# Will this change to a Trainium2 kernel pass its check?

The kernel runs 4 model parts in a row (lintf, samvit, mingru, tinystar) on the 8 cores of one Trainium2 chip. It is written with Tile and Bass and kept as a source tree under src/, which a build step joins into one file. The check builds it, runs it in the instruction-level simulator with the race detector on, and compares the outputs with a reference. The source before the change passes.

## The change

~~~diff
--- a/src/lintf/attend.py
+++ b/src/lintf/attend.py
@@ -3,6 +3,7 @@
 from src.common.mm import bias_row, chain, rows_by
 from src.common.norm import centred, statistics
 from src.common.turn import bf16, scaled, turn
+from src.common.warm import spin
 from src.lintf import config as C
 ALL = slice(0, 512)
 def norm(p):
@@ -41,6 +42,7 @@
         m = (lane if h == 7 else lane.quiet).matmul(out[lo : lo + 64, h // 2, :], t("l.k")[:, h * 64 : h * 64 + 64], t("l.v")[:, h, :], start=True, stop=True)
     return p.dve.after(m).tensor_copy(t("l.mine"), out)
 def stage(p):
+    spin(p, 6, 5, p.ident_ready)
     hT = norm(p)
     kv = keys_values(p, hT)
     share(p, kv)
--- a/src/lintf/mix.py
+++ b/src/lintf/mix.py
@@ -2,6 +2,7 @@
 from src.common.isa import ALU
 from src.common.mm import bias_col, bias_row, chain, cols_by, rows_by
 from src.common.turn import bf16, turn
+from src.common.warm import spin
 from src.lintf import config as C
 ALL = slice(0, 512)
 RESIDUAL = 7
@@ -43,6 +44,7 @@
 def stage(p):
     q = queries(p)
     residual(p)
+    spin(p, 4, 12)
     state = summed(p)
     p.stream.through("s.own", after=state)
     mT = ratio(p, q, state)
--- a/src/lintf/mlp.py
+++ b/src/lintf/mlp.py
@@ -3,6 +3,7 @@
 from src.common.mm import bias_row, chain
 from src.common.norm import centred, statistics
 from src.common.turn import bf16, scaled, turn
+from src.common.warm import spin
 from src.lintf import config as C
 from src.lintf.mix import ALL, RESIDUAL
 def norm(p, x1):
@@ -23,6 +24,7 @@
 def stage(p, x1):
     t, bank = p.t, p.bank[RESIDUAL]
     p.act.engine.preload_act_table(FN.Gelu_apprx_tanh)
+    spin(p, 4, 7)
     h2 = norm(p, x1)
     hid = up_gelu(p, t("l.hid"), t("l.h2T"), t("l.up"), t("l.cols"), C.BIAS_UP, (0, 1, 2, 3), h2, [p.stream.mark("l.up1", "l.up2", "l.up3")] * 4)
     steps = [(t("l.hid")[:, j, :], t("l.down")[:, j, :], hid[j], p.stream.mark(f"l.down{j // 8}")) for j in range(16)]
--- a/src/mingru/mlp.py
+++ b/src/mingru/mlp.py
@@ -2,6 +2,7 @@
 from src.common.mm import bias_row, chain, rows_by
 from src.common.norm import mean_square
 from src.common.turn import bf16, turn
+from src.common.warm import spin
 from src.mingru import config as C
 ALL = slice(0, 512)
 RESIDUAL = 7
@@ -10,11 +11,13 @@
     return p.bank[RESIDUAL].ap[: C.ROWS, :]
 def early(p):
     t = p.t
+    spin(p, 1, 6)
     chain(p, residual(p), [(t("m.order"), t("m.y1")[:, 0:512]), bias_row(p, t("m.rows"), 0, ALL, C.ROWS)], part="first")
 def stage(p):
     t, rows = p.t, C.ROWS
     x1 = chain(p, residual(p), rows_by(t("m.gT"), t("m.wo"), ALL), part="next")
     p.stream.through("t.wv", after=x1)
+    spin(p, 1, 6)
     root = t("root")[:, 0:1]
     m = mean_square(p, residual(p), t("m.xn2"), t("root")[:, 1:2], root, C.EPS, x1)
     xn = p.dve.after(m).scalar_tensor_tensor(t("m.xn2"), residual(p), root[:rows, :], t("m.gm"), ALU.mult, ALU.mult)
--- a/src/mingru/scan.py
+++ b/src/mingru/scan.py
@@ -4,6 +4,7 @@
 from src.mingru import config as C
 def prepare(p):
     t = p.t
+    p.act.engine.preload_act_table(FN.Silu)
     m = consts.columns(p, t("m.vec"), t("m.cols")[:, 0:2], 7, None, p.act)
     p.pool.after(m).tensor_scalar(t("m.cols")[:, 2:3], t("m.cols")[:, 1:2], C.SHIFT, 0.5, ALU.add, ALU.mult)
 def stage(p):
--- a/src/samvit/attend.py
+++ b/src/samvit/attend.py
@@ -4,14 +4,17 @@
 from src.common.mm import bias_row, chain, cols_by, rows_by
 from src.common.norm import centred, statistics
 from src.common.turn import bf16, scaled, turn
+from src.common.warm import spin
 from src.samvit import config as C
 EVEN, ODD = 5, 6
 def prepare(p):
     t = p.t
+    p.act.engine.preload_act_table(FN.Exp)
     p.cols_s = consts.columns(p, t("s.vec"), t("s.cols"), 7, None, p.act)
-    p.pool.tensor_scalar(t("s.half")[:2, :], t("s.rows")[:2, :], 0.5, None, ALU.mult)
+    p.dve.tensor_scalar(t("s.half")[:2, :], t("s.rows")[:2, :], 0.5, None, ALU.mult)
     for par, b in enumerate((EVEN, ODD)):
         chain(p, p.bank[b].ap[:, 0:384], [(t("flip"), t("s.hank")[:, par::2, :])], part="first")
+    spin(p, 4, 12)
 def norm(p, side):
     t, cols = p.t, p.t("s.cols")
     x = t("s.x").rearrange("p a f -> p (a f)")
--- a/src/samvit/mlp.py
+++ b/src/samvit/mlp.py
@@ -3,6 +3,7 @@
 from src.common.mm import bias_row, chain
 from src.common.norm import centred, statistics
 from src.common.turn import bf16, scaled, turn
+from src.common.warm import spin
 from src.samvit import config as C
 RESIDUAL, PARTIAL = 1, 2
 def halves(p, pair):
@@ -38,8 +39,11 @@
     return marks, xh
 def stage(p):
     t = p.t
+    p.act.engine.preload_act_table(FN.Gelu_apprx_tanh)
+    spin(p, 4, 10)
     x1 = projected(p)
-    p.stream.through("t.vn", after=x1)
+    p.stream.through("t.kn", after=x1)
+    spin(p, 4, 7)
     h2, xh = norm(p, x1)
     hid = up_gelu(p, t("s.hid"), t("s.h2T"), t("s.up"), t("s.cols"), C.BIAS_UP, (0, 1, 6, 7), h2, [None] * 3)
     for c, out in enumerate(halves(p, PARTIAL)):
--- a/src/schedule.py
+++ b/src/schedule.py
@@ -80,6 +80,8 @@
         x.gather(t("t.h2s"), t("t.h2T").rearrange("p k r -> p (k r)"))
         x.gather(p.gathered["y2"], t("m.y2"))
         outputs.by_fours(p, p.outs[1], p.gathered["y1"], 0, 16, 0)
+        outputs.by_fours(p, p.outs[2], p.gathered["y2"], 7, 3, 0)
+        outputs.by_fours(p, p.outs[2], p.gathered["y2"], 0, 7, 3)
         with p.section("t_mlp"):
             t_mlp.stage(p)
         x.scatter(t("t.shares"), t("t.part"), "R p (S c) -> S p R c")
@@ -87,6 +89,4 @@
             t_total.stage(p)
         x.gather(t("t.all"), t("t.y"))
         nc.sync.dma_start(out=p.outs[3], in_=t("t.all").rearrange("p s c -> p (s c)"))
-        outputs.by_fours(p, p.outs[2], p.gathered["y2"], 7, 3, 0)
-        outputs.by_fours(p, p.outs[2], p.gathered["y2"], 0, 7, 3)
 
--- a/src/tinystar/attend.py
+++ b/src/tinystar/attend.py
@@ -13,14 +13,14 @@
             last = s == 3 and half == 1
             m = (lane if last else lane.quiet).matmul(pair[out, half, 0:384], t("t.qq")[lo : lo + 64, b, :], t("t.kT")[lo : lo + 64, b, :, :].rearrange("p i n -> p (i n)"), start=True, stop=True)
     return m
-def softmax(p, g, m):
+def highest(p, g, m):
+    return p.dve.after(m).tensor_reduce(p.t("t.top")[:, g : g + 1], p.pairs[1 + g][:, :, 0:384], XY, ALU.max, negate=True)
+def raised(p, g, top):
     t, pair = p.t, p.pairs[1 + g]
-    top = p.dve.after(m).tensor_reduce(t("t.top")[:, g : g + 1], pair[:, :, 0:384], XY, ALU.max, negate=True)
     for half, n in enumerate(SIZES):
         m = p.act.after(top, p.zeros).activation(t("t.pr")[:, g, half, 0:n], pair[:, half, 0:n], FN.Exp, bias=t("t.top")[:, g : g + 1], accum_out=t("t.tot")[:, g, half : half + 1])
     p.bank[2 + 2 * g].free = p.bank[3 + 2 * g].free = m
-    d = p.dve.after(m).tensor_reduce(t("t.inv")[:, g : g + 1], t("t.tot")[:, g, :], X, ALU.add)
-    return m, p.dve.after(d).reciprocal(t("t.inv")[:, g : g + 1], t("t.inv")[:, g : g + 1])
+    return m
 def weights(p, g, m):
     t, bank = p.t, p.bank[g % 2]
     dst = bf16(bank)[:, 0:768].rearrange("p (j r) -> p j r", j=6)
@@ -28,8 +28,7 @@
         lane = p.pe.after(m, bank.free)
         a = (j // 2) * 128
         k = (lane if j == 5 else lane.quiet).transpose(dst[:, j, :], t("t.pr")[:, g, j % 2, a : a + 128], t("ident"))
-    out = t("t.prT")[:, g, :, :]
-    bank.free = p.act.after(k).copy(out, dst) if g == 2 else p.dve.after(k).tensor_copy(out, dst)
+    bank.free = p.dve.after(k).tensor_copy(t("t.prT")[:, g, :, :], dst)
     return bank.free
 def values(p, g, m, v):
     t, out = p.t, p.bank[MIX].ap[:, 64 * g : 64 * g + 64]
@@ -56,13 +55,12 @@
     bank.free = d
     return d
 def stage(p, q, k, v):
-    raw = [scores(p, g, q, k) for g in range(C.GROUPS)]
-    marks, inv = [], []
-    for g in range(C.GROUPS):
-        m, i = softmax(p, g, raw[g])
-        inv.append(i)
-        marks.append(weights(p, g, m))
-    for g in range(C.GROUPS):
-        m = values(p, g, marks[g], v)
-    return collected(p, m, inv)
+    groups = range(C.GROUPS)
+    raw = [scores(p, g, q, k) for g in groups]
+    tops = [highest(p, g, raw[g]) for g in groups]
+    marks = [raised(p, g, tops[g]) for g in groups]
+    for g in groups:
+        m = values(p, g, weights(p, g, marks[g]), v)
+    d = p.dve.after(marks[-1]).tensor_reduce(p.t("t.inv"), p.t("t.tot"), X, ALU.add)
+    return collected(p, m, p.dve.after(d).reciprocal(p.t("t.inv"), p.t("t.inv")))
 
--- a/src/tinystar/config.py
+++ b/src/tinystar/config.py
@@ -2,7 +2,6 @@
 SCALE = 0.125
 SEQS = 12
 TOTAL = 96
-BLOCKS = 6
 GROUPS, PER_GROUP, PAD = 3, 4, 32
 GAIN_A, BIAS_A, BIAS_Q, GAIN_M, BIAS_M, BIAS_UP = 0, 6, 12, 18, 24, 30
 ROW_O, ROW_DOWN, ROW_K, ROW_V = range(4)
--- a/src/tinystar/loads.py
+++ b/src/tinystar/loads.py
@@ -9,8 +9,9 @@
     for m in range(3):
         mine = src[m, bass.ds(core, 1), :, :, :].rearrange("s j n e -> (s j) n e")
         rows = slice(4 * m, 4 * m + 4)
-        loads.append((tile[:, rows, 0:5, :], mine[:, 0:640, :].rearrange("j (p t) e -> p j t e", t=5)))
-        loads.append((tile[:64, rows, 5, :], mine[:, 640:704, :].rearrange("j p e -> p j e")))
+        for part, first, deep in ((tile[0:64, rows, :, :], 0, 6), (tile[64:128, rows, 0:5, :], 384, 5)):
+            keys = mine[:, first : first + 64 * deep, :].rearrange("j (p t) e -> p j t e", t=deep)
+            loads.append((part, keys))
     return loads
 def selection():
     out = np.zeros((8, 12, 96), np.float32)
--- a/src/tinystar/mlp.py
+++ b/src/tinystar/mlp.py
@@ -22,6 +22,7 @@
     xn = centred(p, t("t.xn"), row, t("mean"), t("root")[:, 0:1], root)
     m, src = turned(p, t("t.xn"), range(6), 1, xn)
     h2 = affine(p, t("t.h2T"), src, C.GAIN_M, C.BIAS_M, m)
+    p.act.engine.preload_act_table(FN.Gelu_apprx_tanh)
     p.act.after(xn).copy(t("t.x1"), row)
     return h2
 def stage(p):
--- a/src/tinystar/query.py
+++ b/src/tinystar/query.py
@@ -1,5 +1,5 @@
 from src.common import consts
-from src.common.isa import ALU, F32
+from src.common.isa import ALU, FN
 from src.common.mm import bias_col, bias_row, chain, cols_by, rows_by
 from src.common.norm import centred, statistics
 from src.common.turn import bf16
@@ -12,7 +12,8 @@
     pool.tensor_copy(t("t.swap")[:, 0:64], t("ident")[:, 64:128])
     pool.tensor_copy(t("t.swap")[:, 64:128], t("ident")[:, 0:64])
     pool.tensor_copy(t("t.sel"), t("t.pick"))
-    pool.tensor_scalar(t("t.eighth"), t("t.rows")[0:2, :], 0.125, None, ALU.mult)
+    p.dve.tensor_scalar(t("t.eighth"), t("t.rows")[0:2, :], 0.125, None, ALU.mult)
+    p.act.engine.preload_act_table(FN.Exp)
     p.zeros = [pool.memset(t("t.qq"), 0.0), pool.memset(t("t.pr")[:, :, 1, 320:384], 0.0)]
 def affine(p, out, src, gain, bias, mark):
     cols, shape = p.t("t.cols"), [128, 6, B]
@@ -44,8 +45,9 @@
     marks = []
     for lo, even, odd in ((0, t("t.qT"), swapped), (64, swapped, t("t.qT"))):
         for first, src in ((0, even), (6, odd)):
-            marks.append(p.dve.after(s, p.zeros).tensor_copy(t("t.qq")[lo : lo + 64, :, first : first + 6], src[lo : lo + 64, :, :].rearrange("p k r -> p r k")))
-    p.bank[0].free = marks[-1]
+            dst, part = t("t.qq")[lo : lo + 64, :, first : first + 6], src[lo : lo + 64, :, :].rearrange("p k r -> p r k")
+            marks.append(p.act.after(s, p.zeros).copy(dst, part) if src is swapped else p.dve.after(s, p.zeros).tensor_copy(dst, part))
+    p.bank[0].free = marks
     return marks, new_entries(p, hT)
 def new_entries(p, hT):
     t, rows = p.t, p.t("t.rows")
~~~

## Review

The diff adds calls of spin from src.common.warm in six files, moves output copies in src/schedule.py and splits the key loads in src/tinystar/loads.py. Where is spin defined, who calls it already, and which lines name through and ident_ready?

~~~text
$ grep -rnE 'spin|ident_ready|\.through\(|zeros|preload_act_table|by_fours|BLOCKS|t\.kn|t\.vn' src
src/tinystar/query.py:16:    p.zeros = [pool.memset(t("t.qq"), 0.0), pool.memset(t("t.pr")[:, :, 1, 320:384], 0.0)]
src/tinystar/query.py:47:            marks.append(p.dve.after(s, p.zeros).tensor_copy(t("t.qq")[lo : lo + 64, :, first : first + 6], src[lo : lo + 64, :, :].rearrange("p k r -> p r k")))
src/tinystar/query.py:57:    v = p.act.after(v).copy(t("t.vnew"), vb.ap[:B, 0:64])
src/tinystar/query.py:59:    return k, p.stream.move(t("t.vn")[64:65, :, 5, :], t("t.vnew"), v)
src/tinystar/config.py:5:BLOCKS = 6
src/tinystar/plan.py:15:        ("t.kn", (128, 12, 6, 64), BF16),
src/tinystar/plan.py:16:        ("t.vn", (128, 12, 6, 64), BF16),
src/tinystar/plan.py:35:        ("t.vnew", (12, 64), BF16),
src/tinystar/loads.py:16:    out = np.zeros((8, 12, 96), np.float32)
src/tinystar/loads.py:36:        Batch("t.kn", cache(p, core, "k", t("t.kn"))),
src/tinystar/loads.py:37:        Batch("t.vn", cache(p, core, "v", t("t.vn"))),
src/tinystar/attend.py:20:        m = p.act.after(top, p.zeros).activation(t("t.pr")[:, g, half, 0:n], pair[:, half, 0:n], FN.Exp, bias=t("t.top")[:, g : g + 1], accum_out=t("t.tot")[:, g, half : half + 1])
src/tinystar/attend.py:42:            r = (lane if last else lane.quiet).matmul(out[rows, :], t("t.prT")[:n, g, j, rows], t("t.vn")[:n, b, j, :], start=j == 0, stop=j == 5)
src/tinystar/keys.py:9:            src = t("t.kn")[:, b, 2 * i : 2 * i + 2, :].rearrange("p j e -> p (j e)")
src/tinystar/keys.py:15:    return p.dve.tensor_copy(t("t.kn")[64:128, :, 5, :], t("t.kn")[0:64, :, 5, :])
src/samvit/mlp.py:42:    p.stream.through("t.vn", after=x1)
src/samvit/attend.py:19:    p.stream.through("s.down0", after=m)
src/schedule.py:40:            p.stream.through("l.up0")
src/schedule.py:74:            p.stream.through("t.down")
src/schedule.py:82:        outputs.by_fours(p, p.outs[1], p.gathered["y1"], 0, 16, 0)
src/schedule.py:90:        outputs.by_fours(p, p.outs[2], p.gathered["y2"], 7, 3, 0)
src/schedule.py:91:        outputs.by_fours(p, p.outs[2], p.gathered["y2"], 0, 7, 3)
src/common/warm.py:1:def spin(p, bank, count, after=None):
src/common/outputs.py:3:def by_fours(p, out, gathered, first, count, at):
src/common/consts.py:15:    p.ident_ready = pool.after(a).affine_select(ident, ident, [[-1, 128]], ALU.not_equal, 1.0, base=0, channel_multiplier=1)
src/common/consts.py:30:    m = p.pe.after(ready, p.ident_ready, p.bank[bank].free).transpose(dst, stack, p.t("ident")[:rows, :rows])
src/mingru/mlp.py:17:    p.stream.through("t.wv", after=x1)
src/mingru/scan.py:15:    p.stream.through("m.up", after=mf)
src/lintf/mix.py:47:    p.stream.through("s.own", after=state)
src/lintf/mlp.py:25:    p.act.engine.preload_act_table(FN.Gelu_apprx_tanh)
src/lintf/attend.py:27:    biases = [p.ident_ready, p.stream.mark("l.rows")]
~~~

The grep shows spin defined at src/common/warm.py:1, with no caller before the change; through is called at seven places and p.zeros is read by the activation of src/tinystar/attend.py:20. What does spin write, with which waits, and how does it touch a bank's free mark?

~~~text
$ cat -n src/common/warm.py | sed -n '1,30p'
1	def spin(p, bank, count, after=None):
2	    ident = p.t("ident")
3	    wide = ident.rearrange("p (a n) -> p a n", a=1).to_broadcast([128, 4, 128])
4	    out = p.bank[bank].ap.rearrange("p (a n) -> p a n", a=4)
5	    for i in range(count):
6	        lane = p.pe.after(after, p.bank[bank].free)
7	        m = (lane if i == count - 1 else lane.quiet).matmul(out, ident, wide, start=True, stop=True)
8	    return m
~~~

The grep shows through called in src/schedule.py at lines 40 and 74, and the output copies at lines 82, 90 and 91. In which order do the stages run, and which tiles and gathers lie between lines 20 and 80?

~~~text
$ cat -n src/schedule.py | sed -n '1,80p'
1	from contextlib import ExitStack
2	from src.common import consts, exchange, outputs, slots
3	from src.common.program import Program
4	from src.lintf import attend as l_attend
5	from src.lintf import loads as l_loads
6	from src.lintf import mix as l_mix
7	from src.lintf import mlp as l_mlp
8	from src.lintf import plan as l_plan
9	from src.mingru import loads as m_loads
10	from src.mingru import mlp as m_mlp
11	from src.mingru import plan as m_plan
12	from src.mingru import scan as m_scan
13	from src.mingru import windows as m_windows
14	from src.samvit import attend as s_attend
15	from src.samvit import loads as s_loads
16	from src.samvit import mlp as s_mlp
17	from src.samvit import plan as s_plan
18	from src.samvit import scores as s_scores
19	from src.tinystar import attend as t_attend
20	from src.tinystar import keys as t_keys
21	from src.tinystar import loads as t_loads
22	from src.tinystar import mlp as t_mlp
23	from src.tinystar import plan as t_plan
24	from src.tinystar import query as t_query
25	from src.tinystar import total as t_total
26	PLAN = [*consts.PLAN, *slots.PLAN, *l_plan.PLAN, *s_plan.PLAN, *m_plan.PLAN, *t_plan.PLAN]
27	def fill(p, core):
28	    m_own, m_late = m_loads.batches(p)
29	    t_own, t_first, t_late = t_loads.batches(p, core)
30	    for batches in (l_loads.batches(p), s_loads.batches(p, core), m_own, t_own, m_late, t_first, t_late):
31	        p.stream.add(batches)
32	def run(tc, ins, outs):
33	    with ExitStack() as stack, tc.manual_schedule():
34	        p = Program(tc, ins, outs, PLAN, stack)
35	        t, nc = p.t, p.nc
36	        fill(p, nc.sync.partition_id())
37	        side = nc.vector.snap(nc.vector.partition_id() // 4)
38	        x = stack.enter_context(exchange.opened(p, slots.SENDS, slots.shared(p)))
39	        with p.section("l_attend"):
40	            p.stream.through("l.up0")
41	            consts.make(p)
42	            l_attend.stage(p)
43	        x.gather(t("l.states"), t("l.mine").rearrange("p j f -> p (j f)"))
44	        with p.section("l_mlp"):
45	            x1 = l_mix.stage(p)
46	            y = l_mlp.stage(p, x1)
47	            exchange.swap(p, "rows", t("l.pair")[:, 0, :], t("l.pair")[:, 1, :], y)
48	        x.gather(p.gathered["y0"], t("l.pair")[:, 1, :])
49	        with p.section("s_attend"):
50	            s_attend.prepare(p)
51	            qk, v = s_attend.stage(p, side)
52	            mT = s_scores.stage(p, qk, v)
53	            exchange.swap(p, "heads", t("s.other"), t("s.mT").rearrange("p j r -> p (j r)"), mT)
54	        with p.section("s_mlp"):
55	            m_windows.prepare(p)
56	            s_mlp.early(p)
57	            s_mlp.stage(p)
58	        x.scatter(t("s.halves"), t("s.part"), "R (m S j) c -> S (R m j) c", m=4, j=4)
59	        with p.section("m_scan"):
60	            m_scan.prepare(p)
61	            t_keys.turn(p, range(0, 6), (4, 5), t_keys.double(p))
62	            m_windows.stage(p)
63	        x.gather(t("m.pieces"), t("m.piece").rearrange("p k r -> p (k r)"))
64	        outputs.by_rank(p, p.outs[0], p.gathered["y0"])
65	        x.gather(p.gathered["y1"], t("m.y1"))
66	        with p.section("m_gates"):
67	            t_keys.turn(p, range(6, 12), (0, 1))
68	            m_scan.stage(p)
69	        x.scatter(t("m.gT"), t("m.g"))
70	        with p.section("m_mlp"):
71	            m_mlp.early(p)
72	            m_mlp.stage(p)
73	        with p.section("t_attend"):
74	            p.stream.through("t.down")
75	            t_query.prepare(p)
76	            q, kv = t_query.stage(p)
77	            mT = t_attend.stage(p, q, *kv)
78	            t_mlp.early(p)
79	            t_mlp.project(p, mT)
80	        x.gather(t("t.h2s"), t("t.h2T").rearrange("p k r -> p (k r)"))
~~~

src/common/warm.py lines 6 and 7 make spin wait on the given mark and the bank's free mark and write the whole bank, without setting free; src/schedule.py lines 39 to 79 give the stage order up to the section t_attend. What does Program, imported at schedule.py line 3, give to p.pe and bank?

~~~text
$ cat -n src/common/program.py | sed -n '1,70p'
1	from contextlib import contextmanager
2	from src.common.arena import Arena
3	from src.common.lanes import EPOCH, Lane
4	from src.common.stream import Stream
5	class Bank:
6	    def __init__(self, ap):
7	        self.ap, self.free = ap, None
8	class Program:
9	    def __init__(self, tc, ins, outs, plan, stack):
10	        self.tc, self.nc = tc, tc.nc
11	        nc = tc.nc
12	        self.ins = {k: v[tuple(slice(None) for _ in v.shape)] for k, v in ins.items()}
13	        self.outs = [v[:, :] for v in outs]
14	        engines = dict(pe=nc.tensor, act=nc.scalar, dve=nc.vector, pool=nc.gpsimd)
15	        self.lanes = {k: Lane(k, e, tc.alloc_semaphore("lane_" + k)) for k, e in engines.items()}
16	        self.pe, self.act, self.dve, self.pool = (self.lanes[k] for k in engines)
17	        self.arena = Arena(tc, plan, stack)
18	        self.pairs = self.arena.pairs
19	        self.bank = [Bank(self.pairs[i // 2][:, i % 2, :]) for i in range(8)]
20	        self.stream = Stream(self)
21	    def t(self, name):
22	        return self.arena.ap(name)
23	    @contextmanager
24	    def section(self, name):
25	        done = {}
26	        EPOCH[0] += 1
27	        with self.tc.tile_critical(name=name, done=done):
28	            for lane in self.lanes.values():
29	                lane.begin()
30	            for bank in self.bank:
31	                bank.free = None
32	            self.stream.begin()
33	            self.finished, self.foreign = {}, []
34	            yield
35	            self.stream.finish(done)
36	            for sem, count, ap in self.foreign:
37	                done.setdefault((sem, count), []).append(whole(ap))
38	            for lane in self.lanes.values():
39	                assert lane.covered, f"{name}: the last instructions of {lane.name} raise nothing"
40	                if lane.count:
41	                    late = [whole(a) for n, a in lane.touched.items() if n not in self.finished]
42	                    done.setdefault((lane.sem, lane.count), []).extend(late)
43	            for tensor, mark in self.finished.values():
44	                done.setdefault((mark.sem, mark.count), []).append(tensor)
45	    def finish(self, ap, mark):
46	        self.finished[ap.tensor.name] = (whole(ap), mark)
47	def whole(ap):
48	    t = ap.tensor
49	    return t[tuple(slice(None) for _ in t.shape)]
~~~

The diff changes the argument of p.stream.through in src/samvit/mlp.py from t.vn to t.kn. What does through issue, what does its after mark guard, and what do mark and move return for a batch that has not been issued yet?

~~~text
$ cat -n src/common/stream.py | sed -n '1,60p'
1	from src.common.lanes import Mark
2	RING = 24
3	class Batch:
4	    def __init__(self, name, loads, queue="sync"):
5	        self.name, self.loads, self.queue = name, loads, queue
6	class Stream:
7	    def __init__(self, program):
8	        self.nc = program.nc
9	        self.ring = [program.tc.alloc_semaphore(f"load{i}") for i in range(RING)]
10	        self.order, self.issued = [], 0
11	        self.begin()
12	    def begin(self):
13	        self.count, self.live, self.done = [0] * RING, {}, []
14	    def add(self, batches):
15	        self.order += batches
16	    def through(self, name, after=None):
17	        if after is not None:
18	            self.nc.sync.wait_ge(after.sem, after.count)
19	        while True:
20	            batch = self.order.pop(0)
21	            self.issue(batch)
22	            if batch.name == name:
23	                return
24	    def issue(self, batch):
25	        slot = self.issued % RING
26	        self.issued += 1
27	        engine = getattr(self.nc, batch.queue)
28	        if self.count[slot]:
29	            engine.wait_ge(self.ring[slot], self.count[slot])
30	        for dst, src in batch.loads:
31	            engine.dma_start(out=dst, in_=src).then_inc(self.ring[slot], 16)
32	        self.count[slot] += 16 * len(batch.loads)
33	        mark = self.live[batch.name] = Mark(self.ring[slot], self.count[slot])
34	        self.done += [(mark, dst) for dst, _ in batch.loads]
35	        return mark
36	    def move(self, dst, src, ready):
37	        self.nc.sync.wait_ge(ready.sem, ready.count)
38	        mark = self.issue(Batch("move", [(dst, src)]))
39	        self.done.append((mark, src))
40	        return mark
41	    def mark(self, *names):
42	        return [self.live.get(n) for n in names]
43	    def finish(self, done):
44	        for mark, ap in self.done:
45	            t = ap.tensor
46	            done.setdefault((mark.sem, mark.count), []).append(t[tuple(slice(None) for _ in t.shape)])
~~~

src/common/program.py lines 30 and 31 reset every free mark at a section's start, and stream.py lines 19 to 23 issue batches up to the named one, with marks live inside one section. Which batches stand between t.kn and t.vn, and where does the new key split place the rows?

~~~text
$ cat -n src/tinystar/loads.py | sed -n '1,60p'
1	import numpy as np
2	from concourse import bass
3	from src.common.consts import vector_loads
4	from src.common.stream import Batch
5	from src.tinystar import config as C
6	def cache(p, core, name, tile):
7	    src = p.ins[f"tinystar_{name}_past"].rearrange("(m s j) o n e -> m s j (o n) e", m=3, s=8)
8	    loads = []
9	    for m in range(3):
10	        mine = src[m, bass.ds(core, 1), :, :, :].rearrange("s j n e -> (s j) n e")
11	        rows = slice(4 * m, 4 * m + 4)
12	        loads.append((tile[:, rows, 0:5, :], mine[:, 0:640, :].rearrange("j (p t) e -> p j t e", t=5)))
13	        loads.append((tile[:64, rows, 5, :], mine[:, 640:704, :].rearrange("j p e -> p j e")))
14	    return loads
15	def selection():
16	    out = np.zeros((8, 12, 96), np.float32)
17	    for r in range(8):
18	        for i in range(12):
19	            out[r, i, 32 * (i // 4) + 4 * r + i % 4] = 1
20	    return out
21	def batches(p, core):
22	    i, t = (lambda n: p.ins["tinystar_" + n]), p.t
23	    tiled = lambda src: src.rearrange("(k p) n -> p k n", p=128)
24	    w = lambda name, src: Batch("t." + name, [(t("t." + name), tiled(i(src)))])
25	    row = lambda n: i(n).rearrange("(a n) -> a n", a=1)
26	    table = p.nc.inline_tensor(selection(), name="row_selection")
27	    own = [
28	        Batch("t.vec", vector_loads([i(n) for n in C.VECTORS], t("t.vec")) + [
29	            (t("t.rows")[0:1, :], row("b_o")),
30	            (t("t.rows")[1:2, :], row("b_down")),
31	            (t("t.rows")[2:3, 0:64], row("b_k")),
32	            (t("t.rows")[2:3, 64:128], row("b_k")),
33	            (t("t.rows")[3:4, 0:64], row("b_v")),
34	            (t("t.pick"), table[bass.ds(core, 1), :, :].rearrange("a i n -> (a i) n")),
35	        ]),
36	        Batch("t.kn", cache(p, core, "k", t("t.kn"))),
37	        Batch("t.vn", cache(p, core, "v", t("t.vn"))),
38	    ]
39	    first = [w("wq", "w_q"), Batch("t.wk", [(t("t.wk")[:, :, a, :], tiled(i("w_k"))) for a in range(2)]), w("wv", "w_v")]
40	    return own, first, [w("wo", "w_o"), w("up", "w_up"), w("down", "w_down")]
~~~

program.py line 19 builds banks from the pairs of the Arena imported at line 2, and spin writes banks 6, 4 and 1 in the changed stages. Which lines in src use a bank, name a pair, or set a free mark, so that live data in those banks can be told?

~~~text
$ grep -rnE 'bank\[|\.free|pairs|^RESIDUAL|^EVEN|^MIX|banks' src
src/tinystar/query.py:22:    dst = bf16(p.bank[bank])[:, 0 : 6 * B]
src/tinystar/query.py:24:        lane = p.pe.after(mark, p.bank[bank].free)
src/tinystar/query.py:34:    p.bank[0].free = hT
src/tinystar/query.py:35:    q, qb = None, p.bank[1]
src/tinystar/query.py:42:    s = chain(p, p.bank[0].ap[:, 0 : 6 * B], [(t("t.swap"), t("t.qT").rearrange("p k r -> p (k r)"))], [q, p.bank[0].free])
src/tinystar/query.py:43:    swapped = p.bank[0].ap[:, 0 : 6 * B].rearrange("p (k r) -> p k r", k=6)
src/tinystar/query.py:48:    p.bank[0].free = marks[-1]
src/tinystar/query.py:52:    kb, vb = p.bank[2], p.bank[3]
src/tinystar/query.py:58:    kb.free = vb.free = v
src/tinystar/mlp.py:9:def banks(p, rows):
src/tinystar/mlp.py:10:    return [p.pairs[PAIR][:rows, 0, :], p.pairs[PAIR][:rows, 1, 0:256]]
src/tinystar/mlp.py:13:    for c, out in enumerate(banks(p, B)):
src/tinystar/mlp.py:15:        chain(p, out, steps, [p.bank[4].free, p.bank[5].free], part="first")
src/tinystar/mlp.py:18:    for c, out in enumerate(banks(p, B)):
src/tinystar/mlp.py:20:    row = p.pairs[PAIR][:B, :, :].rearrange("p a f -> p (a f)")[:, 0:768]
src/tinystar/mlp.py:31:    for c, out in enumerate(banks(p, C.TOTAL)):
src/tinystar/attend.py:5:MIX = 2
src/tinystar/attend.py:7:    t, pair = p.t, p.pairs[1 + g]
src/tinystar/attend.py:12:            lane = p.pe.after(q, k, p.bank[2 + 2 * g].free, p.bank[3 + 2 * g].free)
src/tinystar/attend.py:17:    t, pair = p.t, p.pairs[1 + g]
src/tinystar/attend.py:21:    p.bank[2 + 2 * g].free = p.bank[3 + 2 * g].free = m
src/tinystar/attend.py:25:    t, bank = p.t, p.bank[g % 2]
src/tinystar/attend.py:28:        lane = p.pe.after(m, bank.free)
src/tinystar/attend.py:32:    bank.free = p.act.after(k).copy(out, dst) if g == 2 else p.dve.after(k).tensor_copy(out, dst)
src/tinystar/attend.py:33:    return bank.free
src/tinystar/attend.py:35:    t, out = p.t, p.bank[MIX].ap[:, 64 * g : 64 * g + 64]
src/tinystar/attend.py:40:            lane = p.pe.after(m, v if j == 5 else None, p.bank[MIX].free)
src/tinystar/attend.py:45:    t, bank = p.t, p.bank[0]
src/tinystar/attend.py:46:    src = p.bank[MIX].ap[:, 0:192].rearrange("p (g e) -> p g e", g=3)
src/tinystar/attend.py:48:    p.bank[MIX].free = d
src/tinystar/attend.py:51:        lane = p.pe.after(d, bank.free)
src/tinystar/attend.py:56:    bank.free = d
src/tinystar/keys.py:2:def turn(p, seqs, banks, ready=None):
src/tinystar/keys.py:5:        bank = p.bank[banks[n % len(banks)]]
src/tinystar/keys.py:8:            lane = p.pe.after(ready, bank.free)
src/tinystar/keys.py:12:        bank.free = p.dve.after(m).tensor_copy(out, dst) if n % 2 else p.act.after(m).copy(out, dst)
src/samvit/mlp.py:7:RESIDUAL, PARTIAL = 1, 2
src/samvit/mlp.py:9:    return [p.pairs[pair][:, 0, :], p.pairs[pair][:, 1, 0:256]]
src/samvit/mlp.py:25:    row = p.pairs[RESIDUAL][:, :, :].rearrange("p a f -> p (a f)")[:, 0:768]
src/samvit/mlp.py:33:            m = scaled(p, lane, t("s.h2T")[:, k, :], bf16(p.bank[bank])[:, n * 128 : n * 128 + 128],
(104 lines in all)
~~~

The loads show t.vn directly after t.kn, and samvit/mlp.py line 7 gives PARTIAL pair 2, whose half 0 is bank 4 by program.py line 19. The diff spins on bank 4 there. The hazards are spins over live banks, the lost pool order of s.half and t.eighth, and the t.vn timing. Does early in samvit/mlp.py fill bank 4 before stage spins on it?

~~~text
$ cat -n src/samvit/mlp.py | sed -n '1,62p'
1	from src.common.gelu import up_gelu
2	from src.common.isa import ALU, FN
3	from src.common.mm import bias_row, chain
4	from src.common.norm import centred, statistics
5	from src.common.turn import bf16, scaled, turn
6	from src.samvit import config as C
7	RESIDUAL, PARTIAL = 1, 2
8	def halves(p, pair):
9	    return [p.pairs[pair][:, 0, :], p.pairs[pair][:, 1, 0:256]]
10	def early(p):
11	    t, x = p.t, p.t("s.x").rearrange("p a f -> p (a f)")
12	    for c, out in enumerate(halves(p, RESIDUAL)):
13	        cols = C.COLS[c]
14	        steps = [(t("ident"), x[:, C.CHUNKS[c]]), bias_row(p, t("s.rows"), C.ROW_O, cols, 128)]
15	        steps += [(t("s.mT")[:, k, :], t("s.own")[:, k, cols]) for k in range(3)]
16	        chain(p, out, steps, part="first")
17	def projected(p):
18	    t = p.t
19	    other = t("s.other").rearrange("p (k r) -> p k r", k=3)
20	    for c, out in enumerate(halves(p, RESIDUAL)):
21	        x1 = chain(p, out, [(other[:, k, :], t("s.far")[:, k, C.COLS[c]]) for k in range(3)], part="next")
22	    return x1
23	def norm(p, x1):
24	    t, cols = p.t, p.t("s.cols")
25	    row = p.pairs[RESIDUAL][:, :, :].rearrange("p a f -> p (a f)")[:, 0:768]
26	    root = statistics(p, row, C.COLS, t("stat"), t("mean"), t("root")[:, 0:1], C.EPS, x1)
27	    xn = centred(p, t("s.xn"), row, t("mean"), t("root")[:, 0:1], root)
28	    turned = turn(p, t("s.xn"), (0, 6), ([0, 1, 2], [3, 4, 5]), xn)
29	    marks = []
30	    for lane, bank, m0, first in ((p.dve, 0, turned[0], 0), (p.act, 6, turned[1], 3)):
31	        for n in range(3):
32	            k = first + n
33	            m = scaled(p, lane, t("s.h2T")[:, k, :], bf16(p.bank[bank])[:, n * 128 : n * 128 + 128],
34	                       cols[:, C.GAIN_M + k : C.GAIN_M + k + 1], cols[:, C.BIAS_M + k : C.BIAS_M + k + 1], m0)
35	        p.bank[bank].free = m
36	        marks.append(m)
37	    xh = p.act.after(xn).activation(t("s.xh"), row, FN.Copy, scale=0.5)
38	    return marks, xh
39	def stage(p):
40	    t = p.t
41	    x1 = projected(p)
42	    p.stream.through("t.vn", after=x1)
43	    h2, xh = norm(p, x1)
44	    hid = up_gelu(p, t("s.hid"), t("s.h2T"), t("s.up"), t("s.cols"), C.BIAS_UP, (0, 1, 6, 7), h2, [None] * 3)
45	    for c, out in enumerate(halves(p, PARTIAL)):
46	        steps = [bias_row(p, t("s.half"), C.ROW_DOWN, C.COLS[c], 128)]
47	        steps += [(t("s.hid")[:, j, :], t("s.down")[:, j, C.COLS[c]], hid[j], p.stream.mark(f"s.down{j // 6}")) for j in range(12)]
48	        m = chain(p, out, steps)
49	        p.dve.after(m, xh).tensor_tensor(t("s.part")[:, C.COLS[c]], out, t("s.xh")[:, C.COLS[c]], ALU.add)
~~~

No: early chains into RESIDUAL, pair 1, and the PARTIAL chain of samvit/mlp.py line 48 runs after both spins; s.half is read at line 46, in a later section than its writer. In the lintf mix hunk spin takes bank 4 after queries and residual. Do queries or residual leave live data in bank 4 there?

~~~text
$ cat -n src/lintf/mix.py | sed -n '1,60p'
1	from src.common.elu import elu1
2	from src.common.isa import ALU
3	from src.common.mm import bias_col, bias_row, chain, cols_by, rows_by
4	from src.common.turn import bf16, turn
5	from src.lintf import config as C
6	ALL = slice(0, 512)
7	RESIDUAL = 7
8	def queries(p):
9	    t, bank = p.t, p.bank[5]
10	    for j in range(4):
11	        s = slice(j * 128, j * 128 + 128)
12	        steps = cols_by(t("l.hT"), t("l.wq"), s) + [bias_col(p, t("l.rows"), C.ROW_Q, s, 128)]
13	        m = chain(p, bank.ap[:, s], steps)
14	    return elu1(p, t("l.qT").rearrange("p j r -> p (j r)"), bank, t("l.low"), t("l.exp"), m)
15	def residual(p):
16	    t = p.t
17	    return chain(p, p.bank[RESIDUAL].ap, [(t("ident"), t("l.x")), bias_row(p, t("l.rows"), C.ROW_O, ALL, 128)], part="first")
18	def summed(p):
19	    t, bank = p.t, p.bank[6]
20	    out = bank.ap[:, 0:260]
21	    m = chain(p, out, [(t("ident"), t("l.states")[:, s, :]) for s in range(8)])
22	    return p.act.after(m).copy(t("l.state").rearrange("p j f -> p (j f)"), out)
23	def ratio(p, q, state):
24	    t, pair = p.t, p.pairs[0]
25	    for par in range(2):
26	        lo, out = par * 64, pair[:, par, 0:260].rearrange("p (j f) -> p j f", j=4)
27	        for j in range(4):
28	            lane = p.pe.after(q, state)
29	            m = (lane if j == 3 else lane.quiet).matmul(out[:, j, :], t("l.qT")[lo : lo + 64, j, :], t("l.state")[lo : lo + 64, j, :], start=True, stop=True)
30	    both = pair[:, :, 0:260].rearrange("p a (j f) -> p a j f", j=4)
31	    den = t("l.den")
32	    d = p.dve.after(m).tensor_scalar(den, both[:, :, :, 64:65], C.FLOOR, None, ALU.add)
33	    d = p.dve.after(d).reciprocal(den, den)
34	    mixed = t("l.mix").rearrange("p (j a) f -> p a j f", a=2)
35	    d = p.dve.after(d).tensor_tensor(mixed, both[:, :, :, 0:64], den.to_broadcast([128, 2, 4, 64]), ALU.mult)
36	    p.bank[0].free = p.bank[1].free = d
37	    low, high = turn(p, t("l.mix").rearrange("p h f -> p (h f)"), (2, 3), ([0, 1], [2, 3]), d)
38	    src = lambda b: bf16(p.bank[b])[:, 0:256].rearrange("p (k r) -> p k r", k=2)
39	    a = p.dve.after(low).tensor_copy(t("l.mT")[:, 0:2, :], src(2))
40	    b = p.act.after(high).copy(t("l.mT")[:, 2:4, :], src(3))
41	    p.bank[2].free, p.bank[3].free = a, b
42	    return [a, b]
43	def stage(p):
44	    q = queries(p)
45	    residual(p)
46	    state = summed(p)
47	    p.stream.through("s.own", after=state)
48	    mT = ratio(p, q, state)
49	    return chain(p, p.bank[RESIDUAL].ap, rows_by(p.t("l.mT"), p.t("l.wo"), ALL), mT, part="next")
~~~

No: queries uses bank 5 (line 9) and residual bank 7 (lines 7 and 17); mix.py lines 8 to 49 name no bank 4. The query hunk moves t.eighth from Pool to DVE, and the earlier grep showed p.zeros at query.py line 16. Does query.py read t.eighth after its write?

~~~text
$ cat -n src/tinystar/query.py | sed -n '1,59p'
1	from src.common import consts
2	from src.common.isa import ALU, F32
3	from src.common.mm import bias_col, bias_row, chain, cols_by, rows_by
4	from src.common.norm import centred, statistics
5	from src.common.turn import bf16
6	from src.tinystar import config as C
7	B = C.SEQS
8	TILES = (0, 1, 2, 3, 0, 1)
9	def prepare(p):
10	    t, pool = p.t, p.pool
11	    p.cols_t = consts.columns(p, t("t.vec"), t("t.cols"), 7, None, p.act)
12	    pool.tensor_copy(t("t.swap")[:, 0:64], t("ident")[:, 64:128])
13	    pool.tensor_copy(t("t.swap")[:, 64:128], t("ident")[:, 0:64])
14	    pool.tensor_copy(t("t.sel"), t("t.pick"))
15	    pool.tensor_scalar(t("t.eighth"), t("t.rows")[0:2, :], 0.125, None, ALU.mult)
16	    p.zeros = [pool.memset(t("t.qq"), 0.0), pool.memset(t("t.pr")[:, :, 1, 320:384], 0.0)]
17	def affine(p, out, src, gain, bias, mark):
18	    cols, shape = p.t("t.cols"), [128, 6, B]
19	    m = p.dve.after(mark).tensor_tensor(p.t("t.hf"), src, cols[:, gain : gain + 6].rearrange("p (k a) -> p k a", a=1).to_broadcast(shape), ALU.mult)
20	    return p.dve.after(m).tensor_tensor(out, p.t("t.hf"), cols[:, bias : bias + 6].rearrange("p (k a) -> p k a", a=1).to_broadcast(shape), ALU.add)
21	def turned(p, xn, tiles, bank, mark):
22	    dst = bf16(p.bank[bank])[:, 0 : 6 * B]
23	    for n, k in enumerate(tiles):
24	        lane = p.pe.after(mark, p.bank[bank].free)
25	        m = (lane if n == 5 else lane.quiet).transpose(dst[:, n * B : n * B + B], xn[:, k * 128 : k * 128 + 128], p.t("ident")[:B, :B])
26	    return m, dst.rearrange("p (k r) -> p k r", k=6)
27	def stage(p):
28	    t, cols = p.t, p.t("t.cols")
29	    x = t("m.y2")[:B, :]
30	    root = statistics(p, x, C.CHUNKS, t("stat"), t("mean"), t("root")[:, 0:1], C.EPS, None)
31	    xn = centred(p, t("t.xn")[:, 0:512], x, t("mean"), t("root")[:, 0:1], root)
32	    m, src = turned(p, t("t.xn"), TILES, 0, xn)
33	    hT = affine(p, t("t.hT"), src, C.GAIN_A, C.BIAS_A, [m, p.cols_t])
34	    p.bank[0].free = hT
35	    q, qb = None, p.bank[1]
36	    for j in range(6):
37	        q = chain(p, qb.ap[:, j * B : j * B + B], cols_by(t("t.hT"), t("t.wq"), slice(j * 128, j * 128 + 128)), hT)
38	    out = qb.ap[:, 0 : 6 * B].rearrange("p (k r) -> p k r", k=6)
39	    bias = cols[:, C.BIAS_Q : C.BIAS_Q + 6].rearrange("p (k a) -> p k a", a=1).to_broadcast([128, 6, B])
40	    q = p.dve.after(q).tensor_tensor(t("t.hf"), out, bias, ALU.add)
41	    q = p.dve.after(q).tensor_scalar(t("t.qT"), t("t.hf"), C.SCALE, None, ALU.mult)
42	    s = chain(p, p.bank[0].ap[:, 0 : 6 * B], [(t("t.swap"), t("t.qT").rearrange("p k r -> p (k r)"))], [q, p.bank[0].free])
43	    swapped = p.bank[0].ap[:, 0 : 6 * B].rearrange("p (k r) -> p k r", k=6)
44	    marks = []
45	    for lo, even, odd in ((0, t("t.qT"), swapped), (64, swapped, t("t.qT"))):
46	        for first, src in ((0, even), (6, odd)):
47	            marks.append(p.dve.after(s, p.zeros).tensor_copy(t("t.qq")[lo : lo + 64, :, first : first + 6], src[lo : lo + 64, :, :].rearrange("p k r -> p r k")))
48	    p.bank[0].free = marks[-1]
49	    return marks, new_entries(p, hT)
50	def new_entries(p, hT):
51	    t, rows = p.t, p.t("t.rows")
52	    kb, vb = p.bank[2], p.bank[3]
53	    wk = t("t.wk").rearrange("p k a e -> p k (a e)")
54	    k = chain(p, kb.ap[:, 0:B], cols_by(t("t.hT"), wk, slice(0, 128)) + [bias_col(p, rows, C.ROW_K, slice(0, 128), B)], hT)
55	    v = chain(p, vb.ap[:B, 0:64], rows_by(t("t.hT"), t("t.wv"), slice(0, 64)) + [bias_row(p, rows, C.ROW_V, slice(0, 64), B)])
56	    k = p.act.after(k).copy(t("t.kT")[64:128, :, 2, 64], kb.ap[64:128, 0:B])
57	    v = p.act.after(v).copy(t("t.vnew"), vb.ap[:B, 0:64])
58	    kb.free = vb.free = v
59	    return k, p.stream.move(t("t.vn")[64:65, :, 5, :], t("t.vnew"), v)
~~~

The write is at query.py line 15 and lines 1 to 59 hold no read of t.eighth, so the reader is open. Open too: the shape of t.inv, which the diff now fills at once, the readers of s.half, FN imports, and whether the windows prepare at schedule.py line 55 uses bank 4. Which lines settle these names?

~~~text
$ grep -rnE '\binv\b|t\.(inv|tot|eighth)|s\.half"|columns\(|isa import.*FN|bank\[4|\(4, 5|def after|def quiet|windows_prepare|PAIR\b|def prepare|, 4, |\b4\)' src
src/tinystar/query.py:9:def prepare(p):
src/tinystar/query.py:11:    p.cols_t = consts.columns(p, t("t.vec"), t("t.cols"), 7, None, p.act)
src/tinystar/query.py:15:    pool.tensor_scalar(t("t.eighth"), t("t.rows")[0:2, :], 0.125, None, ALU.mult)
src/tinystar/config.py:6:GROUPS, PER_GROUP, PAD = 3, 4, 32
src/tinystar/config.py:8:ROW_O, ROW_DOWN, ROW_K, ROW_V = range(4)
src/tinystar/mlp.py:2:from src.common.isa import FN
src/tinystar/mlp.py:8:PAIR = 2
src/tinystar/mlp.py:10:    return [p.pairs[PAIR][:rows, 0, :], p.pairs[PAIR][:rows, 1, 0:256]]
src/tinystar/mlp.py:15:        chain(p, out, steps, [p.bank[4].free, p.bank[5].free], part="first")
src/tinystar/mlp.py:20:    row = p.pairs[PAIR][:B, :, :].rearrange("p a f -> p (a f)")[:, 0:768]
src/tinystar/mlp.py:29:    x = t("t.h2s").rearrange("p s (k m j) -> p k m s j", k=6, j=4)
src/tinystar/mlp.py:32:        steps = [(t("t.sel"), t("t.x1")[:, C.COLS[c]]), bias_row(p, t("t.eighth"), C.ROW_DOWN, C.COLS[c], C.TOTAL)] + [(t("t.hid")[:, j, :], t("t.down")[:, j, C.COLS[c]], hid[j]) for j in range(3)]
src/tinystar/plan.py:9:        ("t.eighth", (2, 768), BF16),
src/tinystar/plan.py:37:        ("t.tot", (128, 3, 2), F32),
src/tinystar/plan.py:38:        ("t.inv", (128, 3), F32),
src/tinystar/loads.py:11:        rows = slice(4 * m, 4 * m + 4)
src/tinystar/loads.py:19:            out[r, i, 32 * (i // 4) + 4 * r + i % 4] = 1
src/tinystar/attend.py:1:from src.common.isa import ALU, FN, X, XY
src/tinystar/attend.py:20:        m = p.act.after(top, p.zeros).activation(t("t.pr")[:, g, half, 0:n], pair[:, half, 0:n], FN.Exp, bias=t("t.top")[:, g : g + 1], accum_out=t("t.tot")[:, g, half : half + 1])
src/tinystar/attend.py:22:    d = p.dve.after(m).tensor_reduce(t("t.inv")[:, g : g + 1], t("t.tot")[:, g, :], X, ALU.add)
src/tinystar/attend.py:23:    return m, p.dve.after(d).reciprocal(t("t.inv")[:, g : g + 1], t("t.inv")[:, g : g + 1])
src/tinystar/attend.py:44:def collected(p, m, inv):
src/tinystar/attend.py:47:    d = p.dve.after(m, inv).tensor_tensor(t("t.mix"), src, t("t.inv").rearrange("p (g a) -> p g a", a=1).to_broadcast([128, 3, 64]), ALU.mult)
src/tinystar/attend.py:60:    marks, inv = [], []
src/tinystar/attend.py:63:        inv.append(i)
src/tinystar/attend.py:67:    return collected(p, m, inv)
src/samvit/mlp.py:2:from src.common.isa import ALU, FN
src/samvit/mlp.py:28:    turned = turn(p, t("s.xn"), (0, 6), ([0, 1, 2], [3, 4, 5]), xn)
src/samvit/mlp.py:46:        steps = [bias_row(p, t("s.half"), C.ROW_DOWN, C.COLS[c], 128)]
src/samvit/plan.py:9:        ("s.half", (3, 768), BF16),
src/samvit/scores.py:1:from src.common.isa import ALU, FN, X
src/samvit/attend.py:3:from src.common.isa import ALU, FN
src/samvit/attend.py:9:def prepare(p):
src/samvit/attend.py:11:    p.cols_s = consts.columns(p, t("s.vec"), t("s.cols"), 7, None, p.act)
src/samvit/attend.py:12:    p.pool.tensor_scalar(t("s.half")[:2, :], t("s.rows")[:2, :], 0.5, None, ALU.mult)
src/samvit/attend.py:24:    for lane, bank, turned, tiles in ((p.dve, 0, low, (0, 4, 1, 5)), (p.act, 1, high, (2, 3))):
src/samvit/attend.py:34:    qb, kb, vb = p.bank[2], p.bank[3], p.bank[4]
src/schedule.py:37:        side = nc.vector.snap(nc.vector.partition_id() // 4)
src/schedule.py:58:        x.scatter(t("s.halves"), t("s.part"), "R (m S j) c -> S (R m j) c", m=4, j=4)
src/schedule.py:61:            t_keys.turn(p, range(0, 6), (4, 5), t_keys.double(p))
(105 lines in all)
~~~

tinystar/mlp.py line 32 reads t.eighth in t_mlp, the section after its writer's; samvit/mlp.py line 46 does so for s.half; t.inv (128, 3) and t.tot (128, 3, 2) fit the joint reduce; imports shown do not cover mingru/scan.py. Windows was not shown. Does its prepare, run before the s_mlp spins, read bank 4?

~~~text
$ cat -n src/mingru/windows.py | sed -n '1,60p'
1	from src.common.isa import ALU, FN
2	from src.common.mm import chain
3	from src.common.turn import bf16, turn
4	from src.mingru import config as C
5	N = C.OWN
6	def prepare(p):
7	    t, ident = p.t, p.t("ident")
8	    p.pool.tensor_tensor(t("m.fold"), ident[:, 0:64], ident[:, 64:128], ALU.add)
9	    p.pool.tensor_copy(t("m.order")[:, 0 : C.CRIT], ident[:N, C.REST : C.ROWS])
10	    p.pool.tensor_copy(t("m.order")[:, C.CRIT : C.ROWS], ident[:N, 0 : C.REST])
11	def stage(p):
12	    t, fold, halves = p.t, p.t("m.fold"), p.t("s.halves")
13	    low, twin, high = p.bank[0], p.bank[1], p.bank[2]
14	    a = chain(p, low.ap[:N, :], [(fold, halves[:, 0:512])])
15	    b = chain(p, twin.ap[:N, :], [(fold, halves[:, 0:512])])
16	    c = chain(p, high.ap[:N, 0:256], [(fold, halves[:, 512:768])])
17	    y = p.dve.after(a).tensor_copy(t("m.y1")[:, 0:512], low.ap[:N, :])
18	    total, root = t("m.total")[:, 0:1], t("m.total")[:, 1:2]
19	    s = p.act.after(b).activation(t("m.junk"), twin.ap[:N, :], FN.Square, accum_out=total)
20	    s = p.dve.after(s).tensor_scalar(root, total, 1.0 / C.WIDTH, C.EPS, ALU.mult, ALU.add)
21	    s = p.pool.after(s).tensor_tensor(root, root, t("half")[:N, :], ALU.pow)
22	    xn = p.dve.after(y, s).scalar_tensor_tensor(t("m.xn"), t("m.y1")[:, 0:512], root, t("m.ga"), ALU.mult, ALU.mult)
23	    c = p.act.after(c).copy(t("m.y1")[:, 512:768], high.ap[:N, 0:256])
24	    (m,) = turn(p, t("m.xn"), (3,), ([0, 1, 2, 3],), xn)
25	    src = bf16(p.bank[3])[:, 0 : 4 * N].rearrange("p (k r) -> p k r", k=4)
26	    piece = p.dve.after(m).tensor_copy(t("m.piece"), src[:, :, 0 : C.SENT])
27	    low.free, twin.free, high.free, p.bank[3].free = y, s, c, piece
28	    p.finish(t("m.piece"), piece)
~~~

No: windows.py lines 6 to 10 use Pool with ident and fold, no bank, so the s_mlp spins find bank 4 unclaimed by these lines. Arena placement, lanes, exchange, outputs and the FN import of mingru/scan.py were not opened and weigh as open. Does the check on the changed kernel bear out that the change passes?

## Verdict

1. The change adds PE spins, moves t.vn loading later, moves small scalings to DVE, splits cache loads, reorders the softmax and copies y2 out earlier.
2. Spins overwrite a whole bank (warm.py 4-7). Free marks restart per section (program.py 30-31). In l_mlp, mix.py uses banks 5, 7, 6, 0-3 before the later spin on 4; in s_mlp, windows.py 6-10 uses no bank and samvit/mlp.py 10-22 uses pair 1; PARTIAL comes afterwards (45-48). Spin 6 waits on ident_ready.
3. s.half and t.eighth are read in later sections (samvit/mlp.py 46; tinystar/mlp.py 32), so section ends order them.
4. t.vn follows t.kn in the list (loads.py 36-37); the next through issues it, before the move at query.py 59. Its live range shrinks; arena placement is open, likely safe.
5. Both caches take the same permutation: 64*6 + 64*5 = 704 keys; slot 5 of rows 64-127 stays for the copy of keys.py 15 and the new value at row 64.
6. bank 0's free now holds marks of both engines, which weights waits on. ACT waits on top before freeing banks; the joint reduce matches t.tot and t.inv (plan.py 37-38), and collected waits on inv.
7. The y2 copies follow their gather; a block of the sync queue in exchange, which is unread, is likely harmless. The greatest risk, a spin over live PSUM, is closed by step 2 for s_mlp and l_mlp; for fresh sections likely too. It passes.

Forecast: passes.

## The check

~~~text
tile_stack_lintf_samvit_mingru_tinystar.py: 43 modules, 1394 lines
Relative error of output 0 in the simulator: 2.728e-03
Relative error of output 1 in the simulator: 4.133e-03
Relative error of output 2 in the simulator: 5.144e-03
Relative error of output 3 in the simulator: 6.153e-03
1 passed
~~~

## What the pass rests on

The check passed, with relative errors of 2.728e-03 to 6.153e-03 on the four outputs. The l_attend spin is the one whose operand is produced in its own section, by consts.make at schedule.py line 41. Which engine writes ident there, in which steps, and does PE wait on anything in make before the spin?

~~~text
$ cat -n src/common/consts.py | sed -n '1,40p'
1	from src.common.isa import ALU, BF16, F32
2	from src.common.arena import pack
3	FIRST, LAST = "l_attend", "t_sum"
4	PLAN = pack("const", 0, (FIRST, LAST), [
5	    ("ident", (128, 128), BF16),
6	    ("flip", (128, 128), BF16),
7	    ("half", (128, 1), F32),
8	    ("stat", (128, 2, 6), F32),
9	    ("mean", (128, 2), F32),
10	    ("root", (128, 4), F32),
11	])
12	def make(p):
13	    pool, ident, flip = p.pool, p.t("ident"), p.t("flip")
14	    a = pool.memset(ident, 0.0)
15	    p.ident_ready = pool.after(a).affine_select(ident, ident, [[-1, 128]], ALU.not_equal, 1.0, base=0, channel_multiplier=1)
16	    pool.memset(p.t("half"), -0.5)
17	    a = pool.memset(flip, 0.0)
18	    pool.after(a).affine_select(flip, flip, [[1, 128]], ALU.not_equal, 1.0, base=-127, channel_multiplier=1)
19	def vector_loads(vectors, stack):
20	    loads, at = [], 0
21	    for v in vectors:
22	        n = v.shape[0] // 128
23	        loads.append((stack[at : at + n, :], v.rearrange("(a n) -> a n", n=128)))
24	        at += n
25	    assert at == stack.shape[0]
26	    return loads
27	def columns(p, stack, cols, bank, ready, lane):
28	    rows = stack.shape[0]
29	    dst = p.bank[bank].ap.bitcast(BF16)[:, :rows]
30	    m = p.pe.after(ready, p.ident_ready, p.bank[bank].free).transpose(dst, stack, p.t("ident")[:rows, :rows])
31	    if lane is p.act:
32	        out = lane.after(m).copy(cols, dst)
33	    else:
34	        out = lane.after(m).tensor_copy(cols, dst)
35	    p.bank[bank].free = out
36	    return out
~~~

The Lane class imported at program.py line 3 turns after into waits, which the l_attend spin of the diff relies on. How does src/common/lanes.py build a wait from marks, and does a missing mark leave an instruction with no wait?

~~~text
$ grep -rnE . src/common/lanes.py
1:EPOCH = [0]
2:class Mark:
3:    def __init__(self, sem, count):
4:        self.sem, self.count, self.epoch = sem, count, EPOCH[0]
5:class Quiet:
6:    def __init__(self, lane):
7:        self.lane = lane
8:    def __getattr__(self, op):
9:        return lambda *args, **how: self.lane.issue(op, False, args, how)
10:class Lane:
11:    def __init__(self, name, engine, sem):
12:        self.name, self.engine, self.sem = name, engine, sem
13:        self.quiet = Quiet(self)
14:        self.begin()
15:    def begin(self):
16:        self.count, self.covered, self.seen, self.touched = 0, True, {}, {}
17:    def after(self, *marks):
18:        for m in marks:
19:            if isinstance(m, (list, tuple)):
20:                self.after(*m)
21:            elif m is not None and m.epoch == EPOCH[0] and self.seen.get(id(m.sem), 0) < m.count:
22:                self.engine.wait_ge(m.sem, m.count)
23:                self.seen[id(m.sem)] = m.count
24:        return self
25:    def issue(self, op, marked, args, how):
26:        for a in (*args, *how.values()):
27:            tensor = getattr(a, "tensor", None)
28:            if tensor is not None and tensor.name not in self.touched:
29:                self.touched[tensor.name] = a
30:        inst = getattr(self.engine, op)(*args, **how)
31:        self.covered = marked
32:        if not marked:
33:            return None
34:        inst.then_inc(self.sem, 1)
35:        self.count += 1
36:        return Mark(self.sem, self.count)
37:    def __getattr__(self, op):
38:        return lambda *args, **how: self.issue(op, True, args, how)
~~~

Pool alone of the engines in make issues memset and affine_select for ident (consts.py 14 and 15), with no PE instruction in make, and lanes.py line 21 skips a missing mark. The l_attend spin's wait is therefore its guard in that section. Without p.ident_ready, does the check report PE reading ident too early?

The mark p.ident_ready makes PE wait until Pool has raised its lane semaphore for affine_select, consts.py line 15, before the first spin matmul reads ident as both operands. The spin bank's free mark is None at section start, so no other mark stands in warm.py line 6. Without it, PE has no wait of its own in the l_attend section before this matmul, which then likely reads ident while the Pool memset has not yet written it. The check should stop on an uninitialized read of ident, or else the race detector should name Pool's write against PE's read.

~~~diff
--- a/src/lintf/attend.py
+++ b/src/lintf/attend.py
@@ -42,7 +42,7 @@
         m = (lane if h == 7 else lane.quiet).matmul(out[lo : lo + 64, h // 2, :], t("l.k")[:, h * 64 : h * 64 + 64], t("l.v")[:, h, :], start=True, stop=True)
     return p.dve.after(m).tensor_copy(t("l.mine"), out)
 def stage(p):
-    spin(p, 6, 5, p.ident_ready)
+    spin(p, 6, 5)
     hT = norm(p)
     kv = keys_values(p, hT)
     share(p, kv)
~~~

The build should succeed and the simulator should stop in l_attend: PE's first spin matmul likely reads ident before Pool has written it, reported as an uninitialized read, or less likely as a data race on ident.

~~~text
tile_stack_lintf_samvit_mingru_tinystar.py: 43 modules, 1394 lines
E   concourse.bass_interp.WorkerRaceCondition: Worker process crashed during simulation: 1 (exit code 1), 2 (exit code 1), 4 (exit code 1), 5 (exit code 1), 6 (exit code 1), 7 (exit code 1), 8 (exit code 1)
E   Worker 1 raised bass_rust.RaceCondition: Single-core race (core 0)
E   READ(timed_kernel/ident_171) without proper synchronization with prior op WRITE(timed_kernel/ident_171) which is Pool instruction #5, but this READ is only synchronized with Pool instructions through #4.
E   Prior Instruction I-173 :  PL Memset out=[dt.bfloat16@timed_kernel/ident_171_set:[[128, 128], [1, 128]]] mode=Const constant=0  update:S[lane_pool]++1 layer=timed_kernel
E   Current Instruction I-185 :  PE Matmult out=[dt.float32@pair3_set:[[1024, 128], [1, 512]]] in=[dt.bfloat16@timed_kernel/ident_171_set:[[128, 128], [0, 4], [1, 128]], dt.bfloat16@timed_kernel/ident_171_set:[[128, 128], [1, 128]]] start_tensor_calc=True stop_tensor_calc=True tile_size=(128, 128) tile_position=(0, 0)  layer=timed_kernel
E   Prior WRITE AP: PhysicalAccessPattern(ap=[[128, 128], [1, 128]], offset=0, dtype=dt.bfloat16, dynamic_ap_info=None, memref='timed_kernel/ident_171', memsetref='timed_kernel/ident_171_set', shape_register=None, bass_ap=None)
E   Current READ AP: PhysicalAccessPattern(ap=[[128, 128], [0, 4], [1, 128]], offset=0, dtype=dt.bfloat16, dynamic_ap_info=None, memref='timed_kernel/ident_171', memsetref='timed_kernel/ident_171_set', shape_register=None, bass_ap=None)
E   Shadow view of prior WRITE:5
E   Shadow view of current READ:7
E   Prior Instruction Traceback:
E     File "test_sim_stack_lintf_samvit_mingru_tinystar.py", line 1161, in test_tile_stack_lintf_samvit_mingru_tinystar
E       _rtest()
E     File "test_sim_stack_lintf_samvit_mingru_tinystar.py", line 867, in test_tile_stack_lintf_samvit_mingru_tinystar
E       _ret = tile_stack_lintf_samvit_mingru_tinystar_kernel(tc, ins, outs)
E     File "src/main.py:16, in tile_stack_lintf_samvit_mingru_tinystar_kernel
E       schedule__run(tc, ins, outs)
E     File "src/schedule.py:41, in schedule__run
E       common_consts__make(p)
E     File "src/common/consts.py:14, in common_consts__make
E       a = pool.memset(ident, 0.0)
E     File "src/common/lanes.py:38, in <lambda>
E       return lambda *args, **how: self.issue(op, True, args, how)
E     File "src/common/lanes.py:30, in issue
E       inst = getattr(self.engine, op)(*args, **how)
E   Current Instruction Traceback:
E     File "test_sim_stack_lintf_samvit_mingru_tinystar.py", line 1161, in test_tile_stack_lintf_samvit_mingru_tinystar
E       _rtest()
E     File "test_sim_stack_lintf_samvit_mingru_tinystar.py", line 867, in test_tile_stack_lintf_samvit_mingru_tinystar
E       _ret = tile_stack_lintf_samvit_mingru_tinystar_kernel(tc, ins, outs)
E     File "src/main.py:16, in tile_stack_lintf_samvit_mingru_tinystar_kernel
E       schedule__run(tc, ins, outs)
E     File "src/schedule.py:42, in schedule__run
E       lintf_attend__stage(p)
E     File "src/lintf/attend.py:45, in lintf_attend__stage
E       common_warm__spin(p, 6, 5)
E     File "src/common/warm.py:7, in common_warm__spin
E       m = (lane if i == count - 1 else lane.quiet).matmul(out, ident, wide, start=True, stop=True)
E     File "src/common/lanes.py:9, in <lambda>
E       return lambda *args, **how: self.lane.issue(op, False, args, how)
E     File "src/common/lanes.py:30, in issue
E       inst = getattr(self.engine, op)(*args, **how)
E   caused by RuntimeError: in instruction I-185: OpDebugInfo(OpDebugInfoData { op_name: None, tensorizer_id: None, filename: Some("tile_stack_lintf_samvit_mingru_tinystar.py"), lineno: Some(94), bass_funcname: Some("common_lanes__Lane.issue"), kernel_name: Some("test_tile_stack_lintf_samvit_mingru_tinystar:timed_kernel"), 
E   (The other workers' errors are in this exception's `raised`, and on stderr.)
1 failed
~~~

## Why

In the l_attend section Pool writes the tile ident by memset and affine_select (src/common/consts.py:14-15), and the new spin in src/lintf/attend.py reads it on PE. The argument p.ident_ready makes PE wait on lane_pool for the count of the affine_select. With that wait the check passed; with it alone removed, worker 1 raised a RaceCondition between the memset of consts.py:14 and the spin's matmul at src/common/warm.py:7. The runs do not isolate the other spins, the later t.vn load, the moved scalings, the key split, the softmax order or the y2 copies.

In l_attend, where Pool writes ident, the first PE read of ident held behind the mark of the affine_select and raced when the spin came first without that wait.

Read before the verdict: src/common/warm.py:1-30, src/schedule.py:1-80, src/common/program.py:1-70, src/common/stream.py:1-60, src/tinystar/loads.py:1-60, src/samvit/mlp.py:1-62, src/lintf/mix.py:1-60, src/tinystar/query.py:1-59, src/mingru/windows.py:1-60.
